# Will this change to a Trainium2 kernel pass its check?

The kernel runs 3 model parts in a row (lintf, moonenc, read2) on the 8 cores of one Trainium2 chip. It is written with Tile and Bass and kept as a source tree under src/, which a build step joins into one file. The check builds it, runs it in the instruction-level simulator with the race detector on, and compares the outputs with a reference. The source before the change passes.

## The change

~~~diff
--- a/src/lintf/layer.py
+++ b/src/lintf/layer.py
@@ -41,7 +41,7 @@
     with exchange.open_(k, 2, t.part[1]) as cc:
         send_tiles(k, cc, t.part[1], t.yq)
 def total(k, t):
-    return other.Total(k, t)
+    other.total(k, t)
 def keep_rows(k, t):
     rows = k.nc.dram_tensor("y0_mine", [96, 1024], BF)
     for y0, cols in zip(t.y0, (slice(0, FIRST), slice(FIRST, WIDTH))):
--- a/src/lintf/rest.py
+++ b/src/lintf/rest.py
@@ -1,5 +1,5 @@
 from src.common.arena import PSUM
-from src.common.core import counts
+from src.common.core import counts, touch, whole
 from src.common.products import product
 from src.lintf import finish
 from src.lintf.config import FIRST, HALF, TILES
@@ -27,18 +27,15 @@
         done[(k.e3, self.count)] = [t.hidT, t.w_dn, *(t.yq[i] for i in sorted(tiles)), *(k.banks[b] for b in BANKS)]
         if self.x is not None:
             done[(k.e1, 1)] = [self.x, t.y0[0]]
-class Total:
-    def __init__(self, k, t):
-        self.k, self.t = k, t
-    def fill(self):
+def total(k, t):
+    done = {}
+    with k.tc.tile_critical(name="lintf_rest", done=done):
+        touch(k.nc.vector, t.y0[1])
         for h in range(2):
-            finish.total(self.k, self.t, 1, h, BANKS[h]).then_inc(self.k.e2, 1)
-    def after(self):
-        for h in range(2):
-            self.k.nc.vector.wait_ge(self.k.e2, h + 1)
-            finish.add(self.k, self.t, 1, h, BANKS[h]).then_inc(self.k.e3, 1)
-    def end(self, done):
-        k, t = self.k, self.t
-        counts(done, (k.e2, 2))
-        done[(k.e3, 2)] = [t.y0[1], t.part[1], t.res, k.const.ones, k.const.b_mdown, k.const.ident, *(k.banks[b] for b in BANKS)]
+            finish.total(k, t, 1, h, BANKS[h]).then_inc(k.mm, 1)
+            k.nc.vector.wait_ge(k.mm, h + 1)
+            finish.add(k, t, 1, h, BANKS[h]).then_inc(k.mm_d, 1)
+        counts(done, (k.mm, 2))
+        done[(k.mm_d, 2)] = [t.y0[1], t.part[1], t.res, k.const.ones, k.const.b_mdown, k.const.ident, *(k.banks[b] for b in BANKS)]
+        whole(done)
 
--- a/src/moonenc/norm.py
+++ b/src/moonenc/norm.py
@@ -25,8 +25,6 @@
         put.then_inc((k.flip_a, k.flip_d)[g], 1)
     if beside:
         beside.after()
-    else:
-        warm.inline(k, PSUM["idle"], 2)
 def ready(k, left_a, left_d):
     k.nc.tensor.wait_ge(k.flip_a, left_a + 1)
     k.nc.tensor.wait_ge(k.flip_d, left_d + 1)
--- a/src/read2/gate.py
+++ b/src/read2/gate.py
@@ -1,18 +1,22 @@
 from src.common.arena import PSUM
-from src.common import constants, flips
+from src.common import constants, flips, warm
 from src.common.core import Act, Alu, counts, touch, whole
 from src.common.products import product
 from src.read2 import roots
 from src.read2.config import HID, KT, rows_of
-def fold(k, t):
-    done, gain = {}, constants.column(k, "read2_g_m")
-    with k.tc.tile_critical(name="read_fold", done=done):
+class Fold:
+    def __init__(self, k, t):
+        self.k, self.t = k, t
+    def fill(self):
+        warm.inline(self.k, PSUM["idle"], 13)
+    def after(self):
+        k, t, gain = self.k, self.t, constants.column(self.k, "read2_g_m")
         for kk in range(KT):
             n, w = rows_of(kk), t.w_gu[:, kk].rearrange("p j n -> p (j n)")
-            put = k.nc.gpsimd.tensor_scalar(w[:n], w[:n], gain[:n, kk:kk + 1], None, op0=Alu.mult)
-        k.nc.gpsimd.memset(t.hf[:, KT - 1:, :], 0.0).then_inc(k.e0, 1)
-        done[(k.e0, 1)] = [t.w_gu, t.hf, k.const.cols]
-        whole(done)
+            put = k.nc.vector.tensor_scalar(w[:n], w[:n], gain[:n, kk:kk + 1], None, op0=Alu.mult)
+        put.then_inc(k.e3, 1)
+    def end(self, done):
+        done[(self.k.e3, 1)] = [self.t.w_gu, self.k.const.cols]
 def hidden(k, t):
     nc, ps = k.nc, k.banks[PSUM["read.gate"]]
     roots.squares(k, t, t.xA[:])
--- a/src/read2/layer.py
+++ b/src/read2/layer.py
@@ -2,7 +2,7 @@
 from src.common.core import BF
 from src.read2 import enter, gate, gather, merge, readout
 def fold(k, t):
-    gate.fold(k, t)
+    return gate.Fold(k, t)
 def clear(k, t):
     merge.clear(k, t)
 def enter_and_share(k, t, x):
--- a/src/read2/merge.py
+++ b/src/read2/merge.py
@@ -1,15 +1,16 @@
 from src.common.arena import PSUM
 from src.common import flips, softmax, warm
 from src.common.core import Alu, AX, counts, touch, whole
-from src.read2.config import WIDTH
+from src.read2.config import KT, WIDTH
 BANKS = PSUM["read.merge"]
 def clear(k, t):
     done = {}
     with k.tc.tile_critical(name="read_clear", done=done):
         for one in t.oA:
             k.nc.gpsimd.memset(one[:], 0.0)
+        k.nc.gpsimd.memset(t.hf[:, KT - 1:, :], 0.0)
         k.nc.gpsimd.memset(t.stA[:], 1.0).then_inc(k.e0, 1)
-        done[(k.e0, 1)] = [*t.oA, t.stA]
+        done[(k.e0, 1)] = [*t.oA, t.stA, t.hf]
         whole(done)
 def weights(k, t):
     nc = k.nc
--- a/src/schedule.py
+++ b/src/schedule.py
@@ -42,17 +42,17 @@
     moonenc.attend_and_share(k, mt, 0, 4)
     table.run(k, rt, 4)
     moonenc.finish(k, mt, 0, 0, lintf.rest(k, lt, 6))
-    lintf.share_rest(k, lt)
     n = weights.run("load_table5", n, moonenc_plan.qkvo_loads(mt, ins, 1) + dn1 + tables[:2] + tables[5:], pace=4)
-    moonenc.enter_and_share(k, mt, 1, mt.x, lintf.total(k, lt))
-    y0 = lintf.keep_rows(k, lt)
+    moonenc.enter_and_share(k, mt, 1, mt.x)
     table.run(k, rt, 0)
     moonenc.attend_and_share(k, mt, 1, 4)
     table.run(k, rt, 1)
-    moonenc.finish(k, mt, 1, 0)
     n = weights.run("load_read", n, read2_plan.mlp_loads(rt, ins), pace=5)
-    read2.fold(k, rt)
+    moonenc.finish(k, mt, 1, 0, read2.fold(k, rt))
+    lintf.share_rest(k, lt)
     read2.enter_and_share(k, rt, mt.x)
+    lintf.total(k, lt)
+    y0 = lintf.keep_rows(k, lt)
     read2.clear(k, rt)
     moonenc.round_rows(k, mt)
     read2.gate_and_share(k, rt)
~~~

## Review

The diff moves lintf.share_rest, lintf.total and keep_rows later in src/schedule.py and makes read2.fold a beside object of moonenc.finish. What order of calls stands around those hunks, and which plans and loads come before and after them?

~~~text
$ cat -n src/schedule.py | sed -n '1,75p'
1	from src.common import constants, core, norms, own, stream
2	from src.lintf import fold
3	from src.lintf import layer as lintf
4	from src.lintf import plan as lintf_plan
5	from src.moonenc import layer as moonenc
6	from src.moonenc import plan as moonenc_plan
7	from src.read2 import layer as read2
8	from src.read2 import plan as read2_plan
9	from src.read2 import table
10	def run(tc, ins, outs):
11	    k = core.Core(tc)
12	    k.const, k.norm, k.own = constants.place(k), norms.place(k), own.place(k)
13	    lt, mt, rt = lintf_plan.place(k), moonenc_plan.place(k), read2_plan.place(k)
14	    with tc.manual_schedule():
15	        program(k, lt, mt, rt, ins, outs)
16	    k.close()
17	def program(k, lt, mt, rt, ins, outs):
18	    weights = stream.Stream(k)
19	    tables = read2_plan.table_loads(rt, ins)
20	    n = weights.run("load_first", 0, lintf_plan.first_loads(lt, ins), queues=lintf_plan.FIRST_QUEUES)
21	    norms.prepare(k)
22	    constants.prepare(k)
23	    fold.selectors(k, lt)
24	    own.prepare(k)
25	    small = constants.late_loads(k.const, ins) + moonenc_plan.angle_loads(mt, ins)
26	    n = weights.run("load_lintf", n, lintf_plan.later_loads(lt, ins) + moonenc_plan.qkvo_loads(mt, ins, 0) + small)
27	    lintf.attend_and_share(k, lt)
28	    constants.turn_late(k)
29	    lintf.fold_up(k, lt, 5)
30	    lintf.project_and_share(k, lt)
31	    moonenc.heads(k, mt)
32	    moonenc.tables(k, mt)
33	    (up0, dn0), (up1, dn1) = (moonenc_plan.mlp_loads(mt, ins, l) for l in range(2))
34	    n = weights.run("load_moon0", n, up0 + dn0 + tables[2:3], pace=1)
35	    lintf.expand_and_share(k, lt, 10)
36	    table.run(k, rt, 2)
37	    lintf.finish(k, lt)
38	    n = weights.run("load_table3", n, tables[3:5], pace=2)
39	    moonenc.enter_and_share(k, mt, 0, lt.y0[0], lintf.rest(k, lt, 0, mt.x))
40	    table.run(k, rt, 3)
41	    n = weights.run("load_moon1", n, up1, pace=3)
42	    moonenc.attend_and_share(k, mt, 0, 4)
43	    table.run(k, rt, 4)
44	    moonenc.finish(k, mt, 0, 0, lintf.rest(k, lt, 6))
45	    lintf.share_rest(k, lt)
46	    n = weights.run("load_table5", n, moonenc_plan.qkvo_loads(mt, ins, 1) + dn1 + tables[:2] + tables[5:], pace=4)
47	    moonenc.enter_and_share(k, mt, 1, mt.x, lintf.total(k, lt))
48	    y0 = lintf.keep_rows(k, lt)
49	    table.run(k, rt, 0)
50	    moonenc.attend_and_share(k, mt, 1, 4)
51	    table.run(k, rt, 1)
52	    moonenc.finish(k, mt, 1, 0)
53	    n = weights.run("load_read", n, read2_plan.mlp_loads(rt, ins), pace=5)
54	    read2.fold(k, rt)
55	    read2.enter_and_share(k, rt, mt.x)
56	    read2.clear(k, rt)
57	    moonenc.round_rows(k, mt)
58	    read2.gate_and_share(k, rt)
59	    table.run(k, rt, 5)
60	    read2.sum_and_share(k, rt)
61	    halves = [(y0[:, 512 * c:512 * c + 512], outs[0][:, 512 * c:512 * c + 512]) for c in range(2)]
62	    read2.read_and_share(k, rt, halves, (mt.y1[:], outs[1]), 7)
63	    read2.finish(k, rt, outs[2], 30)
~~~

The calls show share_rest moving from line 45, before load_table5 at line 46, to after load_read at line 53, with total and keep_rows behind it. lintf_plan.place at line 13 places lintf's tiles. Where do yq, y0, part and res lie, and which of them share bytes with others?

~~~text
$ cat -n src/lintf/plan.py | sed -n '1,62p'
1	from src.common.core import BF, F32
2	def place(k):
3	    t = k.arena.place_all("lintf", [
4	        *((f"x{i}", "table", 2048 * i, (128, 1024), BF) for i in range(6)),
5	        ("xT", "table", 12288, (128, 8, 768), BF),
6	        *((f"w_{n}", "table", 24576 + 2048 * j, (128, 8, 128), BF) for j, n in enumerate("qkv")),
7	        ("high", "table", 30720, (6, 384), BF),
8	        ("pairs", "table", 31488, (6, 384), BF),
9	        ("rows", "table", 32256, (6, 6, 128), BF),
10	        ("six", "table", 33792, (128, 6, 6), BF),
11	        ("b6", "table", 33888, (128, 8, 6), BF),
12	        ("sel", "table", 34016, (128, 12), BF), ("low", "table", 34048, (6, 1), F32), ("one", "table", 34080, (128, 1), F32),
13	        ("e", "table", 39936, (128, 3, 256), F32),
14	        ("w_g", "table", 43008, (128, 8, 3, 128), BF),
15	        ("qk", "table", 33792 + 320, (128, 3, 384), BF),
16	        ("g_row", "table", 36864, (1, 1024), BF), ("b_row", "table", 50688, (1, 1024), BF), ("b_qkv", "table", 52736, (1, 384), BF),
17	        ("state", "table", 53504, (128, 2, 65), BF),
18	        ("g_cols", "const", 1440, (128, 8), F32),
19	        ("w_o", "flip", 0, (128, 8, 1024), BF),
20	        ("w_up", "flip", 16384, (128, 8, 512), BF),
21	        ("b_up", "flip", 54272, (128, 4), F32),
22	        ("w_dn", "moon", 54912, (128, 4, 1024), BF),
23	        *((f"h2A{c}", "flip", 32768 + 3072 * c, (128, 8, 2, 96), BF) for c in range(4)),
24	        ("hidT", "table", 0, (128, 4, 6, 128), BF),
25	        ("part0", "flip", 0, (96, 8, 416), BF), ("part1", "flip", 6656, (96, 8, 608), BF),
26	        ("sT", "live", 0, (128, 6, 2, 256), BF),
27	        ("qkT", "live", 6144, (128, 3, 768), BF),
28	        *((f"yp{i}", "live", 2048 * i, (128, 416), BF) for i in range(6)),
29	        *((f"yq{i}", "table", 46080 + 1216 * i, (128, 608), BF) for i in range(6)),
30	        ("va", "flip", 51200, (128, 6, 2, 65), BF),
31	        ("mix", "live", 13856, (128, 6, 128), BF),
32	        ("mixT", "mail", 0, (128, 8, 6, 16), BF),
33	        ("mixA", "mail", 1856, (128, 8, 96), BF),
34	        ("res", "live", 13856, (96, 1024), F32),
35	        *((f"h2T{c}", "mail", 384 * c, (128, 2, 96), BF) for c in range(4)),
36	        ("h2", "live", 19616, (96, 1024), BF),
37	        ("y0_0", "flip", 16384, (96, 416), BF), ("y0_1", "flip", 17216, (96, 608), BF),
38	    ])
39	    t.x = [getattr(t, f"x{i}") for i in range(6)]
40	    t.w = [t.w_q, t.w_k, t.w_v]
41	    t.y0 = [t.y0_0, t.y0_1]
42	    t.h2A, t.h2T = [t.h2A0, t.h2A1, t.h2A2, t.h2A3], [t.h2T0, t.h2T1, t.h2T2, t.h2T3]
43	    t.yp, t.yq = ([getattr(t, f"{name}{i}") for i in range(6)] for name in ("yp", "yq"))
44	    t.part = [t.part0, t.part1]
45	    return t
46	def first_loads(t, ins):
47	    rows = [(t.g_row, t.g_row[:], ins["lintf_g_a"].rearrange("(o n) -> o n", o=1)), (t.b_row, t.b_row[:], ins["lintf_b_a"].rearrange("(o n) -> o n", o=1))]
48	    x = [(t.x[i], t.x[i][:], ins["lintf_x"][128 * i:128 * i + 128, :]) for i in range(6)]
49	    w = [(t.w[j], t.w[j][:], ins["lintf_w_" + n].rearrange("(p k) n -> p k n", p=128)) for j, n in enumerate("qkv")]
50	    own = [(t.b_qkv, t.b_qkv[:, 128 * j:128 * j + 128], ins["lintf_b_" + n].rearrange("(o n) -> o n", o=1)) for j, n in enumerate("qkv")]
51	    return [*rows, w[0], w[1], w[2], x[1], x[0], *own, *x[2:]]
52	FIRST_QUEUES = (0, 1, 0, 1, 0, 1) + 8 * (0,)
53	def later_loads(t, ins):
54	    loads = []
55	    for w, n, order, parts in ((t.w_o, "w_o", "(k p)", 4), (t.w_up, "w_mup", "(p k)", 2), (t.w_dn, "w_mdown", "(k p)", 2)):
56	        src = ins["lintf_" + n].rearrange(f"{order} n -> p k n", p=128)
57	        step = src.shape[1] // parts
58	        loads += [(w, w[:, c * step:(c + 1) * step, :], src[:, c * step:(c + 1) * step, :]) for c in range(parts)]
59	    return loads
~~~

Lines 25, 29, 34 and 37 place part1 at flip 6656 (8 * 608 * 2 = 9728 bytes, ending at 16384), yq at table 46080 to 53376, res at live 13856 and y0_1 at flip 17216. read2_plan.place is at schedule line 13. Where do read2's tables and mlp weights lie against yq, and where hf?

~~~text
$ cat -n src/read2/plan.py | sed -n '1,60p'
1	from src.common.core import BF, F32
2	from src.read2.config import GROUP, GROUPS, PAIRS
3	def place(k):
4	    t = k.arena.place_all("read", [
5	        *((f"tab{q}", "table", 9216 * q, (128, 8, 576), BF) for q in range(PAIRS)),
6	        *((f"wide{q}", "flip", 9216 * q, (128, 4, 1024), BF) for q in range(PAIRS)),
7	        *((f"last{q}", "flip", 9216 * q + 8192, (128, 512), BF) for q in range(PAIRS)),
8	        ("P", "moon", 0, (128, 3, 512), BF),
9	        ("PT", "moon", 3072, (128, 3, 4, 128), BF),
10	        ("acc", "moon", 6144, (128, 576), F32),
11	        ("o", "mail", 0, (128, 576), BF),
12	        ("st", "mail", 1152, (128, 2), F32),
13	        ("diag", "moon", 9600, (128, 8, 128), BF),
14	        ("w_gu", "moon", 16640, (128, 5, 2, 192), BF),
15	        ("w_dn", "moon", 20480, (96, 2, 640), BF),
16	        ("x2", "moon", 23040, (16, 640), BF),
17	        ("sg", "moon", 24320, (128, 192), F32),
18	        ("hid", "moon", 25088, (128, 192), BF),
19	        ("hidT", "moon", 25472, (96, 2, 128), BF),
20	        ("xT", "mail", 1664, (128, 5, 16), BF),
21	        ("xA", "mail", 1856, (128, 8, 5, 16), BF),
22	        ("xK", "moon", 27424, (128, 5, 128), BF),
23	        ("sq", "moon", 28704, (128, 5, 128), BF),
24	        ("yT", "mail", 0, (128, 8, 5, 16), BF),
25	        ("yA", "moon", 31264, (128, 8, 5, 16), BF),
26	        ("z", "moon", 32544, (128, 5, 16), F32),
27	        ("zT", "mail", 1664, (128, 5, 16), BF),
28	        ("hA", "mail", 1856, (128, 8, 5, 16), BF),
29	        ("hf", "moon", 34304, (128, 6, 128), BF),
30	        ("mx", "moon", 35840, (128, GROUPS), F32),
31	        ("sums", "moon", 35904, (128, GROUPS), F32),
32	        ("neg", "moon", 35968, (128, 4), F32),
33	        ("alpha", "moon", 36000, (128, 4), F32),
34	        ("wt", "moon", 36128, (128, 8), F32),
35	        ("all", "moon", 36160, (128, 8), F32),
36	        ("tiny", "moon", 36192, (128, 4), F32),
37	        ("ms", "moon", 36224, (128, 1), F32),
38	        ("rstd", "moon", 36256, (128, 1), F32),
39	        *((f"oA{g}", "moon", 41600 + 2304 * g, (128, 2, 576), BF) for g in range(4)),
40	        ("stA", "moon", 50816, (128, 8, 2), F32),
41	        ("res", "mail", 0, (128, 576), BF),
42	    ])
43	    t.oA = [getattr(t, f"oA{g}") for g in range(4)]
44	    for name in ("tab", "wide", "last"):
45	        setattr(t, name, [getattr(t, f"{name}{q}") for q in range(PAIRS)])
46	    return t
47	def mlp_loads(t, ins):
48	    out = []
49	    for j, n in enumerate(("w_gate", "w_up")):
50	        src = ins["read2_" + n]
51	        out.append((t.w_gu, t.w_gu[:, :4, j, :], src[:512].rearrange("(k p) n -> p k n", p=128)))
52	        out.append((t.w_gu, t.w_gu[:64, 4, j, :], src[512:]))
53	    src = ins["read2_w_down"].rearrange("(k p) n -> p k n", p=96)
54	    return out + [(t.w_dn, t.w_dn[:, :, :576], src), (t.w_dn, t.w_dn[:, :, 576:], src[:, :, 512:])]
55	def table_loads(t, ins):
56	    rows = 2 * GROUP
57	    return [(t.tab[q], t.tab[q][:], ins["read2_table"][rows * q:rows * q + rows].rearrange("(p b) n -> p b n", p=128)) for q in range(PAIRS)]
~~~

Line 5 places tab5 at table 46080 to 55296, over all of yq (46080 to 53376). Line 6 places wide0 at flip 0 to 8192 and wide1 at 9216 to 17408, over part1; last1 starts at 17408 in y0_1. schedule.py calls table.run at lines 49, 51 and 59: which tiles does it write, and when?

~~~text
$ cat -n src/read2/table.py | sed -n '1,50p'
1	from src.common.arena import PSUM
2	from src.common.core import counts, whole
3	def flip(k, t, q, b, base):
4	    if b >= 4:
5	        k.nc.tensor.wait_ge((k.flip_a, k.flip_d)[b % 2], b // 2 - 1)
6	    bank = k.half(base + b % 4)
7	    for kk in range(4):
8	        put = k.nc.tensor.transpose(bank[:, 128 * kk:128 * kk + 128], t.tab[q][:, b, 128 * kk:128 * kk + 128], k.const.ident[:])
9	    put.then_inc(k.flip, 1)
10	def keep(k, t, q, b, base):
11	    engine, event = ((k.nc.scalar, k.flip_a), (k.nc.vector, k.flip_d))[b % 2]
12	    engine.wait_ge(k.flip, b + 1)
13	    src = k.half(base + b % 4)[:, :512].rearrange("p (k v) -> p k v", k=4)
14	    (engine.tensor_copy if b % 2 else engine.copy)(t.wide[q][:, :, 128 * b:128 * b + 128], src).then_inc(event, 1)
15	def last(k, t, q, base):
16	    nc, bank = k.nc, k.half(base)
17	    nc.tensor.wait_ge(k.flip_a, 3)
18	    for b in range(4):
19	        for g in range(2):
20	            put = nc.tensor.transpose(bank[64 * g:64 * g + 64, 128 * b:128 * b + 128], t.tab[q][:, 4 * g + b, 512:], k.const.ident[:])
21	    put.then_inc(k.flip, 1)
22	    nc.scalar.wait_ge(k.flip, 9)
23	    nc.scalar.copy(t.last[q][:], bank[:, :512]).then_inc(k.flip_a, 1)
24	def run(k, t, q):
25	    done, b, base = {}, k.banks, PSUM["table"][0]
26	    with k.tc.tile_critical(name=f"table{q}", done=done):
27	        for n in range(8):
28	            flip(k, t, q, n, base)
29	            keep(k, t, q, n, base)
30	        last(k, t, q, base)
31	        counts(done, (k.flip, 9))
32	        done[(k.flip_a, 5)] = [t.tab[q], k.const.ident, t.wide[q], t.last[q], *b[base:base + 4]]
33	        done[(k.flip_d, 4)] = [t.wide[q], b[base + 1], b[base + 3]]
34	        whole(done)
~~~

place_all of k.arena, called at line 3 of lintf's plan and line 4 of read2's, puts tab5 and yq in table, and part1, y0_1, wide0, wide1 and last1 in flip. Where in src is place_all defined, and which lines of it handle two tiles that share bytes?

~~~text
$ grep -rnE 'place_all|class Arena|overlap|release|tile_release' src
src/common/arena.py:34:class Arena:
src/common/arena.py:50:    def place_all(self, prefix, rows):
src/common/constants.py:14:    return k.arena.place_all("const", [
src/common/exchange.py:33:def release(cc, n, *buffers):
src/common/exchange.py:34:    return cc.remote_sem_update_broadcast(cc.sems[n], release=[b[:] for b in buffers]).ins.remote_sem_inc()
src/common/exchange.py:43:    credit = release(cc, first + 2, slot)
src/common/norms.py:3:    return k.arena.place_all("norm", [
src/moonenc/plan.py:13:    return k.arena.place_all("moon", rows + [
src/read2/plan.py:4:    t = k.arena.place_all("read", [
src/lintf/plan.py:3:    t = k.arena.place_all("lintf", [
~~~

Table lines 14 and 23 write wide[q] and last[q], and run(0) and run(1) now precede share_rest. Hazards: (a) tab5 over yq, (b) part1 and y0_1 against wide0, wide1, last1, (c) counts on k.mm, (d) hf, w_gu. Grep points to src/common/arena.py:34-50: how does place_all give overlapping tiles their memory?

~~~text
$ cat -n src/common/arena.py | sed -n '1,80p'
1	from concourse import mybir
2	BF, F32 = mybir.dt.bfloat16, mybir.dt.float32
3	SIZE = {BF: 2, F32: 4}
4	REGIONS = {
5	    "const": (0, 6400),
6	    "mail": (6400, 3392),
7	    "moon": (9792, 66560),
8	    "table": (76352, 55296),
9	    "flip": (131648, 55296),
10	    "live": (186944, 25888),
11	}
12	TOTAL = 212832
13	BANKS, PAIRED = 8, 4
14	PSUM = {
15	    "lintf.flip": (0, 1),
16	    "lintf.sums": (5, 6, 7, 5),
17	    "lintf.qkv": (2, 3), "lintf.heads": 5,
18	    "lintf.rows": 4,
19	    "lintf.scores": 6, "lintf.state": 7,
20	    "lintf.mix": (0, 1, 0),
21	    "lintf.project": (0, 1), "lintf.norm2": (2, 3),
22	    "lintf.up": (0, 1, 2, 3, 4, 5, 6, 7), "lintf.down": (0, 1, 2, 3),
23	    "lintf.finish": 0, "lintf.rest": (1, 6),
24	    "moon.angles": 5, "moon.norm": (7, 5), "moon.k_q": (0, 2), "moon.v": (4, 5), "moon.heads": (3, 6),
25	    "moon.scores": (0, 1),
26	    "moon.rows": 4, "moon.by_token": 7, "moon.weights": (5, 6),
27	    "moon.mix": (7, 0, 2),
28	    "moon.project": 0, "moon.up": (1, 2, 3), "moon.down": 4,
29	    "read.enter": 0, "read.gate": 0, "read.roots": (1, 5), "read.hid": 2, "read.down": (3, 4),
30	    "read.logits": (0, 1, 2, 3), "read.flip": (4, 5), "read.out": (6, 7), "read.merge": (0, 4),
31	    "table": (0, 1, 2, 3),
32	    "idle": 6,
33	}
34	class Arena:
35	    def __init__(self, nc):
36	        self.nc, self.base, self.placed = nc, -(-nc.sbuf_base // 32) * 32, {}
37	        self.slab = nc.sbuf_tensor("slab", [128, TOTAL // 4], F32)
38	        self.slab.__enter__()
39	    def close(self):
40	        self.slab.__exit__(None, None, None)
41	    def place(self, name, region, at, shape, dtype):
42	        first, size = REGIONS[region]
43	        need = SIZE[dtype]
44	        for n in shape[1:]:
45	            need *= n
46	        assert at % 32 == 0 and at + need <= size, f"{name}: {at} + {need} bytes in {region} ({size})"
47	        assert name not in self.placed, name
48	        self.placed[name] = self.nc.alloc_sbuf_tensor_at(name, list(shape), dtype, offset=self.base + first + at)
49	        return self.placed[name]
50	    def place_all(self, prefix, rows):
51	        out = type(prefix, (), {})()
52	        for name, region, at, shape, dtype in rows:
53	            setattr(out, name, self.place(f"{prefix}_{name}", region, at, shape, dtype))
54	        return out
~~~

Lines 41-54 fix each tile by offset and refuse a repeated name or a region overrun, without a test against another tile, so tab5 and yq share bytes. The overlap rests on alloc_sbuf_tensor_at at line 48. How do the libraries treat a tensor whose bytes another tensor has taken?

~~~text
$ grep -rnE 'alloc_sbuf_tensor_at|stale|overlap|another tensor|owner|clobber' lib/concourse
(library or docs, not printed)
~~~

Those library lines did not show how bytes taken by another tensor are treated; that remains open for the simulator. In schedule line 46, weights.run still loads tables[5:], tab5, ahead of the moved share_rest. What does stream, imported at schedule line 1, wait for before its DMAs write the tiles?

~~~text
$ cat -n src/common/stream.py | sed -n '1,60p'
1	from src.common.core import whole
2	RING = 16
3	class Stream:
4	    def __init__(self, k):
5	        self.k = k
6	        self.ring = [k.tc.alloc_semaphore(f"load{r}") for r in range(RING)]
7	    def run(self, name, first, loads, pace=0, queues=(0,)):
8	        k, done = self.k, {}
9	        with k.tc.tile_critical(name=name, done=done):
10	            if pace:
11	                k.nc.sync.wait_ge(k.pace, pace)
12	            for n, (tensor, dst, src) in enumerate(loads):
13	                slot, turn = (first + n) % RING, n // RING
14	                queue = (k.nc.sync, k.nc.scalar)[queues[n % len(queues)]]
15	                if turn:
16	                    queue.wait_ge(self.ring[slot], 16 * turn)
17	                queue.dma_start(out=dst, in_=src).then_inc(self.ring[slot], 16)
18	                done[(self.ring[slot], 16 * turn + 16)] = [tensor]
19	            whole(done)
20	        return first + len(loads)
~~~

Lines 9-19 put the loads in one tile_critical, gated at line 11 by k.pace at 4 for load_table5. What increments k.pace, what does whole add, and which lines name hf?

~~~text
$ grep -rnE '\bpace\b|def (whole|touch|counts|send_tiles|share_rest|keep_rows)|\byq\b|t\.y0|t\.part|k\.mm\b|k\.mm_d\b|read_partition|t\.hf' src
src/schedule.py:34:    n = weights.run("load_moon0", n, up0 + dn0 + tables[2:3], pace=1)
src/schedule.py:38:    n = weights.run("load_table3", n, tables[3:5], pace=2)
src/schedule.py:39:    moonenc.enter_and_share(k, mt, 0, lt.y0[0], lintf.rest(k, lt, 0, mt.x))
src/schedule.py:41:    n = weights.run("load_moon1", n, up1, pace=3)
src/schedule.py:46:    n = weights.run("load_table5", n, moonenc_plan.qkvo_loads(mt, ins, 1) + dn1 + tables[:2] + tables[5:], pace=4)
src/schedule.py:53:    n = weights.run("load_read", n, read2_plan.mlp_loads(rt, ins), pace=5)
src/common/core.py:25:        self.pace = tc.alloc_semaphore("pace")
src/common/core.py:30:def counts(done, *pairs):
src/common/core.py:33:def whole(done):
src/common/core.py:37:def touch(engine, *tensors):
src/common/stream.py:7:    def run(self, name, first, loads, pace=0, queues=(0,)):
src/common/stream.py:10:            if pace:
src/common/stream.py:11:                k.nc.sync.wait_ge(k.pace, pace)
src/moonenc/tail.py:15:        counts(done, (k.flip, 2), (k.flip_a, 1), (k.flip_d, 1), (k.mm, 5), (k.mm_a, 3))
src/moonenc/tail.py:16:        done[(k.mm, 1)] = [weight(t, "w_o", l)]
src/moonenc/tail.py:17:        done[(k.mm_d, 2)] = [
src/moonenc/weigh.py:26:    put.then_inc(k.mm, 1)
src/moonenc/weigh.py:28:    k.nc.scalar.wait_ge(k.mm, n + 1)
src/moonenc/mlp.py:13:    put.then_inc(k.mm, 1)
src/moonenc/mlp.py:16:    k.nc.scalar.wait_ge(k.mm, 2 + g)
src/moonenc/mlp.py:34:    put.then_inc(k.mm, 1)
src/moonenc/mlp.py:35:    nc.vector.wait_ge(k.mm, 5)
src/moonenc/mlp.py:36:    nc.vector.tensor_tensor(t.x[:], out, t.x[:], op=Alu.add).then_inc(k.mm_d, 1)
src/moonenc/enter.py:12:    product(k, k.banks[BANKS[n]][:OWN, :WIDTH], steps).then_inc(k.mm, 1)
src/moonenc/enter.py:28:    nc.vector.wait_ge(k.mm, 1 + n)
src/moonenc/enter.py:75:        counts(done, (k.flip, 4), (k.flip_a, 2), (k.mm, 2), (k.low, 2), (k.top, 2), (k.exp, 2), (k.val, 2))
src/moonenc/outproj.py:8:    product(k, k.banks[PSUM["moon.project"]][:OWN, :WIDTH], [(t.mixA[:, h, :], w[:, h, :]) for h in range(HEADS)]).then_inc(k.mm, 1)
src/moonenc/outproj.py:9:    nc.tensor.nop().then_inc(k.pace, 1)
src/moonenc/outproj.py:10:    nc.vector.wait_ge(k.mm, 1)
src/moonenc/outproj.py:11:    nc.vector.tensor_tensor(t.x[:], k.banks[PSUM["moon.project"]][:OWN, :WIDTH], t.x[:], op=Alu.add).then_inc(k.mm_d, 1)
src/moonenc/prepare.py:9:        product(k, bank[:96, :32], own.steps(k, [t.raw[:, i].rearrange("p j d -> p (j d)") for i in range(6)])).then_inc(k.mm, 1)
src/moonenc/prepare.py:10:        nc.scalar.wait_ge(k.mm, 1)
src/moonenc/prepare.py:17:        counts(done, (k.mm, 1))
src/moonenc/attend.py:27:                k.nc.tensor.nop().then_inc(k.pace, 1)
src/moonenc/attend.py:45:    counts(done, (k.e0, 1), (k.e1, 2), (k.score, 6), (k.score_d, 6), (k.low, 6), (k.flip, 4), (k.flip_d, 6), (k.mm, weigh.COUNT), (k.exp, weigh.COUNT),
src/read2/readout.py:14:        nc.vector.tensor_scalar(t.hf[:, kk, :], t.xK[:, kk, :], gain[:, kk:kk + 1], None, op0=Alu.mult).then_inc(k.e3, 1)
src/read2/readout.py:17:        put = nc.vector.tensor_scalar(t.hf[rows, 4 + g, :], t.xK[rows, 4, :], gain[rows, 4:5], None, op0=Alu.mult)
src/read2/readout.py:27:        k.nc.tensor.matmul(out, t.hf[:, kk, :], t.wide[q][:, kk, GROUP * g:GROUP * g + GROUP], start=kk == 0, stop=False)
src/read2/readout.py:30:    k.nc.tensor.matmul(out, t.hf[:, 4 + g, :], t.last[q][:], start=False, stop=True).then_inc(k.score, 1)
src/read2/readout.py:101:        touch(k.nc.vector, t.xK, t.hf, t.mx, t.neg, t.PT, t.acc, t.o)
(90 lines in all)
~~~

Outproj line 9 and attend line 27 increment k.pace; the list shows 40 of its 90 lines and did not show whole's body, share_rest or yq in lintf. Core.py lines 30-37 hold counts, whole and touch. Does a critical tell Tile of tensors whose bytes another tensor covers?

~~~text
$ cat -n src/common/core.py | sed -n '1,60p'
1	from concourse import mybir
2	from src.common import arena
3	BF, F32 = mybir.dt.bfloat16, mybir.dt.float32
4	Act, Alu, AX = mybir.ActivationFunctionType, mybir.AluOpType, mybir.AxisListType
5	EVENTS = (
6	    "stat", "rsq", "shift", "scaled",
7	    "flip", "flip_a", "flip_d",
8	    "mm", "mm_a", "mm_d",
9	    "low", "exp", "top",
10	    "val", "val_a",
11	    "score", "score_a", "score_d",
12	    "pv", "pv_d", "pv_a",
13	    "e0", "e1", "e2", "e3",
14	)
15	class Core:
16	    def __init__(self, tc):
17	        self.tc, self.nc = tc, tc.nc
18	        nc = self.nc
19	        self.arena = arena.Arena(nc)
20	        self.pairs = [nc.alloc_psum_tensor(f"pair{b}", [128, 1024], F32) for b in range(arena.PAIRED // 2)]
21	        single = [nc.alloc_psum_tensor(f"bank{b}", [128, 512], F32) for b in range(arena.PAIRED, arena.BANKS)]
22	        self.banks = [pair[:, 512 * h:512 * h + 512] for pair in self.pairs for h in range(2)] + [one[:] for one in single]
23	        for name in EVENTS:
24	            setattr(self, name, tc.alloc_semaphore(name))
25	        self.pace = tc.alloc_semaphore("pace")
26	    def half(self, b):
27	        return self.banks[b].bitcast(BF)
28	    def close(self):
29	        self.arena.close()
30	def counts(done, *pairs):
31	    for event, count in pairs:
32	        done.setdefault((event, count), [])
33	def whole(done):
34	    for event, tensors in done.items():
35	        handles = {str(one.name): one for one in (getattr(t, "tensor", t) for t in tensors)}
36	        done[event] = [one[:] for one in handles.values()]
37	def touch(engine, *tensors):
38	    engine.clobber_nop([engine.lower_ap(getattr(t, "tensor", t)[:]) for t in tensors])
~~~

Core.py lines 33-38 name tensors only; they did not show how Tile orders tensors that share bytes. Schedule lines 45-46 put tab5's load behind share_rest before the change. Which lines in docs say how the simulator reports a read of replaced bytes?

~~~text
$ grep -rnE 'overlap|same bytes|same address|alloc_sbuf_tensor_at|manual_schedule|uninit|unwritten|another tensor' docs
(library or docs, not printed)
~~~

The docs lines did not show the simulator's report. Load_read, gated at pace 5, now precedes finish(1), whose Fold uses w_gu. Which lines increment k.pace, under which condition, and where does moonenc run beside?

~~~text
$ grep -rnE '\.pace, 1|^            if |beside\.|outproj\.|tile_critical\(name="moon' src
src/common/stream.py:10:            if pace:
src/moonenc/norm.py:12:        beside.fill()
src/moonenc/norm.py:27:        beside.after()
src/moonenc/tail.py:12:        outproj.run(k, t, l)
src/moonenc/tail.py:21:            beside.end(done)
src/moonenc/enter.py:81:            beside.end(done)
src/moonenc/outproj.py:9:    nc.tensor.nop().then_inc(k.pace, 1)
src/moonenc/prepare.py:8:    with k.tc.tile_critical(name="moon_tables", done=done):
src/moonenc/prepare.py:23:    with k.tc.tile_critical(name="moon_heads", done=done):
src/moonenc/attend.py:26:            if l == 0:
src/moonenc/attend.py:27:                k.nc.tensor.nop().then_inc(k.pace, 1)
src/build.py:35:            if isinstance(n, ast.Name) and not isinstance(n.ctx, ast.Load):
src/build.py:37:            if isinstance(n, (ast.ExceptHandler, ast.MatchAs, ast.MatchStar)) and n.name:
src/build.py:52:            if ours and (n not in self.tree.body or getattr(n, "level", 0)):
src/build.py:54:            if ours:
src/build.py:93:            if not local(n.id) and (n.id in self.own or n.id in self.names):
src/build.py:99:            if not scopes and self.prefix:
src/build.py:172:            if n not in m.drop:
src/build.py:185:            if x not in begun and (x in m.strong or not any(needs(x, y, set()) for y in begun - set(order))):
src/lintf/layer.py:21:        outproj.run(k, t)
src/lintf/mlp.py:45:            if turn == 1:
src/lintf/mlp.py:46:                k.nc.tensor.nop().then_inc(k.pace, 1)
src/lintf/rest.py:15:            if m >= 2:
src/lintf/finish.py:22:        k.nc.tensor.nop().then_inc(k.pace, 1)
~~~

The grep showed k.pace increments in lintf/mlp.py 46, lintf/finish.py 22, attend.py 27 (layer 0) and outproj.py 9; beside runs at norm.py 12 and 27. It did not show norm's place against outproj or the entry waits of finish(1), so whether load_read's wait for pace 5 can deadlock stays open. The shared bytes decide whether the check reports a bad read.

## Verdict

1. The change moves share_rest, total and keep_rows (schedule.py 45-48) behind load_table5, table.run(0), table.run(1) and finish(1).
2. Before, share_rest sent yq ahead of tab5's load, and keep_rows copied y0 ahead of table.run(0).
3. yq: lintf/plan.py 29 places it at table 46080 to 53376; read2/plan.py 5 places tab5 at 46080 to 55296. Schedule line 46 still loads tables[5:]; the later send reads tab5's bytes. Hazard (a) likely fires.
4. y0_0: lintf/plan.py 37, flip 16384 to 17216, lies inside wide1, 9216 to 17408; y0_1 (17216 to 18432) meets wide1 and last1. table.py 14 and 23 write these before total and keep_rows. Hazard (b) likely fires.
5. part1, flip 6656 to 16384, is then received over wide0 and wide1, which readout.py 27 reads. Hazard (b) likely fires here too.
6. arena.py 48 fixes addresses without an overlap test. A race seems unlikely, and order alone does not restore the bytes.
7. Open: load_read waits for pace 5, likely from outproj.py 9 in finish(1), whose Fold needs w_gu; a wait at body entry would deadlock. Likely it sits at the vector access. k.mm counts and hf (moved to clear) are open too, with less weight.
8. Steps 3 to 5 weigh most: a read of bytes that are now another tensor's.

Forecast: bad read.

## The check

~~~text
tile_stack_lintf_moonenc_read2.py: 48 modules, 2018 lines
E   concourse.bass_interp.WorkerFailure: Worker process crashed during simulation: 1 (exit code 1), 2 (exit code 1), 3 (exit code 1), 4 (exit code 1), 5 (exit code 1), 6 (exit code 1), 7 (exit code 1), 8 (exit code 1)
E   Worker 1 raised RuntimeError: Attempt to read data for sbuf tensor timed_kernel/lintf_yq0_154 (id: 67) accessed memory that's potentially conflicting with
E     - timed_kernel/read_tab5_213 (debug: Some(OpDebugInfo(OpDebugInfoData { op_name: None, tensorizer_id: None, filename: Some("tile_stack_lintf_moonenc_read2.py"), lineno: Some(51), bass_funcname: Some("common_arena__Arena.place"), kernel_name: Some("test_tile_stack_lintf_moonenc_read2:timed_kernel"), 
E    [len(self.mem_ids) = 175]
E   caused by RuntimeError: in instruction I-2929: OpDebugInfo(OpDebugInfoData { op_name: None, tensorizer_id: None, filename: Some("tile_stack_lintf_moonenc_read2.py"), lineno: Some(384), bass_funcname: Some("common_exchange__scatter"), kernel_name: Some("test_tile_stack_lintf_moonenc_read2:timed_kernel"), 
E   (The other workers' errors are in this exception's `raised`, and on stderr.)
1 failed
~~~

## Finding the cause

The check showed that sending lintf_yq0 met read_tab5's bytes, a bad read as hazard (a). A cure by placement must also keep res, part1 and y0 alive until the later total. moonenc_plan.place from schedule line 13 holds moonenc's tiles: which of them lie in table, flip and live?

~~~text
$ cat -n src/moonenc/plan.py | sed -n '1,80p'
1	from src.common.core import BF, F32
2	from src.moonenc.config import KP
3	def place(k):
4	    rows = [(f"w_{n}{l}", "moon", 3328 * j, (KP, 4, 416), BF) for j, n in enumerate("qkv") for l in range(2)]
5	    rows += [(f"w_o{l}", "moon", 9984, (52, 8, 416), BF) for l in range(2)]
6	    for l in range(2):
7	        at = 16640 + 24960 * l
8	        rows += [
9	            (f"w_up{l}", "moon", at, (KP + 1, 4, 1664), BF),
10	            (f"w_dn{l}", "moon", at + 13312, (128, 13, 416), BF),
11	            (f"b_dn{l}", "moon", at + 24128, (1, 416), BF),
12	        ]
13	    return k.arena.place_all("moon", rows + [
14	        ("pT", "live", 0, (128, 4608), BF),
15	        ("turn", "live", 0, (96, 4, 8, 16, 2), F32),
16	        ("out", "live", 4096, (52, 8, 3, 96), BF),
17	        ("vB", "live", 4608, (52, 768), BF),
18	        ("gT", "live", 0, (128, 13, 96), BF),
19	        ("got", "live", 17952, (128, 8, 3, 96), BF),
20	        ("kB", "flip", 51200, (128, 768), BF),
21	        ("qB", "flip", 52736, (128, 768), BF),
22	        ("V", "flip", 54304, (128, 6, 53), BF),
23	        ("mix", "live", 9216, (128, 6, 52), BF),
24	        ("mixT", "live", 9856, (52, 8, 96), BF),
25	        ("hd_k", "live", 9216, (96, 8, 52), BF),
26	        ("hd_q", "live", 10048, (96, 8, 52), BF),
27	        ("mixA", "live", 11392, (52, 8, 96), BF),
28	        ("h", "live", 12928, (96, 416), BF),
29	        ("hT", "live", 24896, (128, 4, 96), BF),
30	        ("x", "live", 22848, (96, 416), F32),
31	        ("nm", "live", 24512, (128, 6), BF),
32	        ("inv", "live", 24544, (128, 6), F32),
33	        ("tab", "live", 24576, (96, 2, 16, 2), F32),
34	        ("raw", "live", 22848, (128, 6, 2, 16), BF),
35	        ("y1", "live", 12928, (96, 416), BF),
36	    ])
37	def weight(t, name, l):
38	    return getattr(t, f"{name}{l}")
39	def qkvo_loads(t, ins, l):
40	    out = []
41	    for n in "kqv":
42	        w = weight(t, f"w_{n}", l)
43	        out.append((w, w[:], ins[f"moonenc_w_{n}"][l].rearrange("(p k) n -> p k n", p=KP)))
44	    w = weight(t, "w_o", l)
45	    return out + [(w, w[:], ins["moonenc_w_o"][l].rearrange("(h e) n -> e h n", h=8))]
46	def mlp_loads(t, ins, l):
47	    up, dn, bd = (weight(t, n, l) for n in ("w_up", "w_dn", "b_dn"))
48	    return [
49	        (up, up[:KP], ins["moonenc_w_up"][l].rearrange("(p k) n -> p k n", p=KP)),
50	        (up, up[KP:, 3, :], ins["moonenc_b_up"][l].rearrange("(o n) -> o n", o=1)),
51	    ], [
52	        (dn, dn[:], ins["moonenc_w_down"][l].rearrange("(k p) n -> p k n", p=128)),
53	        (bd, bd[:], ins["moonenc_b_down"][l].rearrange("(o n) -> o n", o=1)),
54	    ]
55	def angle_loads(t, ins):
56	    return [(t.raw, t.raw[:, :, j, :], ins[n].rearrange("(i p) n -> p i n", p=128)) for j, n in enumerate(("moonenc_cos", "moonenc_sin"))]
~~~

Moonenc's rows show none in table, flip tiles from 51200 up, and live tiles apart from res at 13856 to 17952. Which lines of lintf place tiles in table, flip or live, and where does it use yq, part and y0?

~~~text
$ grep -rnE '"(table|flip|live)", [a-z0-9]|t\.(yq|part|y0|yp|res|hidT)\b' src/lintf
src/lintf/layer.py:27:    with exchange.open_(k, 2, t.part[0]) as cc:
src/lintf/layer.py:29:        send_tiles(k, cc, t.part[0], t.yp)
src/lintf/layer.py:41:    with exchange.open_(k, 2, t.part[1]) as cc:
src/lintf/layer.py:42:        send_tiles(k, cc, t.part[1], t.yq)
src/lintf/layer.py:47:    for y0, cols in zip(t.y0, (slice(0, FIRST), slice(FIRST, WIDTH))):
src/lintf/mlp.py:21:    dst = t.hidT[:, m, :, 64 * c:64 * c + 64].rearrange("p i (r a) -> p r i a", r=4)
src/lintf/mlp.py:27:    steps = [(t.hidT[:, kk, i, :], t.w_dn[:, kk, :FIRST]) for kk in range(4)]
src/lintf/mlp.py:33:    copy(t.yp[i][:], k.banks[PSUM["lintf.down"][i % 4]][:, :FIRST]).then_inc(event, 1)
src/lintf/mlp.py:37:        touch(k.nc.scalar, t.hidT, *t.yp)
src/lintf/mlp.py:38:        touch(k.nc.vector, *t.yp)
src/lintf/mlp.py:52:            done[((k.pv_a, k.pv_d)[i % 2], i // 2 + 1)] = [t.yp[i]]
src/lintf/mlp.py:54:        done[(k.pv_d, 3)] += [*t.h2A, t.w_up, t.b_up, t.hidT, t.w_dn, k.const.ident, *b]
src/lintf/plan.py:4:        *((f"x{i}", "table", 2048 * i, (128, 1024), BF) for i in range(6)),
src/lintf/plan.py:5:        ("xT", "table", 12288, (128, 8, 768), BF),
src/lintf/plan.py:6:        *((f"w_{n}", "table", 24576 + 2048 * j, (128, 8, 128), BF) for j, n in enumerate("qkv")),
src/lintf/plan.py:7:        ("high", "table", 30720, (6, 384), BF),
src/lintf/plan.py:8:        ("pairs", "table", 31488, (6, 384), BF),
src/lintf/plan.py:9:        ("rows", "table", 32256, (6, 6, 128), BF),
src/lintf/plan.py:10:        ("six", "table", 33792, (128, 6, 6), BF),
src/lintf/plan.py:11:        ("b6", "table", 33888, (128, 8, 6), BF),
src/lintf/plan.py:12:        ("sel", "table", 34016, (128, 12), BF), ("low", "table", 34048, (6, 1), F32), ("one", "table", 34080, (128, 1), F32),
src/lintf/plan.py:13:        ("e", "table", 39936, (128, 3, 256), F32),
src/lintf/plan.py:14:        ("w_g", "table", 43008, (128, 8, 3, 128), BF),
src/lintf/plan.py:15:        ("qk", "table", 33792 + 320, (128, 3, 384), BF),
src/lintf/plan.py:16:        ("g_row", "table", 36864, (1, 1024), BF), ("b_row", "table", 50688, (1, 1024), BF), ("b_qkv", "table", 52736, (1, 384), BF),
src/lintf/plan.py:17:        ("state", "table", 53504, (128, 2, 65), BF),
src/lintf/plan.py:19:        ("w_o", "flip", 0, (128, 8, 1024), BF),
src/lintf/plan.py:20:        ("w_up", "flip", 16384, (128, 8, 512), BF),
src/lintf/plan.py:21:        ("b_up", "flip", 54272, (128, 4), F32),
src/lintf/plan.py:23:        *((f"h2A{c}", "flip", 32768 + 3072 * c, (128, 8, 2, 96), BF) for c in range(4)),
src/lintf/plan.py:24:        ("hidT", "table", 0, (128, 4, 6, 128), BF),
src/lintf/plan.py:25:        ("part0", "flip", 0, (96, 8, 416), BF), ("part1", "flip", 6656, (96, 8, 608), BF),
src/lintf/plan.py:26:        ("sT", "live", 0, (128, 6, 2, 256), BF),
src/lintf/plan.py:27:        ("qkT", "live", 6144, (128, 3, 768), BF),
src/lintf/plan.py:28:        *((f"yp{i}", "live", 2048 * i, (128, 416), BF) for i in range(6)),
src/lintf/plan.py:29:        *((f"yq{i}", "table", 46080 + 1216 * i, (128, 608), BF) for i in range(6)),
src/lintf/plan.py:30:        ("va", "flip", 51200, (128, 6, 2, 65), BF),
src/lintf/plan.py:31:        ("mix", "live", 13856, (128, 6, 128), BF),
src/lintf/plan.py:34:        ("res", "live", 13856, (96, 1024), F32),
src/lintf/plan.py:36:        ("h2", "live", 19616, (96, 1024), BF),
(58 lines in all)
~~~

Besides lintf's rows, the common modules also place tiles through the arena, as arena.py's grep showed for const and norm. Do any of their lines place tiles in table, flip or live?

~~~text
$ grep -rnE '"(table|flip|live|mail|moon|const)",|\.place\(' src/common
src/common/arena.py:53:            setattr(out, name, self.place(f"{prefix}_{name}", region, at, shape, dtype))
src/common/core.py:7:    "flip", "flip_a", "flip_d",
src/common/constants.py:14:    return k.arena.place_all("const", [
src/common/constants.py:15:        ("ident", "const", 0, (128, 128), BF),
src/common/constants.py:16:        ("mask", "const", 256, (128, 256), BF),
src/common/constants.py:17:        ("ones", "const", 1472, (128, 128), BF),
src/common/constants.py:18:        ("raw", "const", 768, (ROWS, 128), BF),
src/common/constants.py:19:        ("cols", "const", 1024, (128, ROWS), F32),
src/common/constants.py:20:        ("late", "const", 1152, (128, WIDE), BF),
src/common/constants.py:21:        ("late_f", "const", 1312, (128, WIDE), F32),
src/common/constants.py:22:        ("b_o", "const", 1728, (1, 1024), BF),
src/common/constants.py:23:        ("b_mdown", "const", 3776, (1, 1024), BF),
src/common/own.py:5:    return k.arena.place("own", "flip", 45056, (128, TILES * (OWN + PART)), BF)
src/common/norms.py:4:        ("st", "const", 5824, (128, 6, 2, 6), F32),
src/common/norms.py:5:        ("mv", "const", 6112, (128, 6, 2), F32),
src/common/norms.py:6:        ("root", "const", 6176, (128, 6), F32),
src/common/norms.py:7:        ("shift", "const", 6208, (128, 6), F32),
src/common/norms.py:8:        ("power", "const", 6240, (128, 1), F32),
~~~

The printed rows give the regions; the exchange decides when remote cores may write part1. How do open_, release and scatter declare a remote write to Tile?

~~~text
$ cat -n src/common/exchange.py | sed -n '1,80p'
1	from concourse import mybir
2	from concourse.replica_groups import get_cc_xor_peer_info
3	CORES = [list(range(8))]
4	BITS = mybir.dt.uint16
5	def open_(k, sems, *buffers):
6	    return k.tc.collective(replica_groups=CORES, shared_outs=[b[:] for b in buffers], sems=sems)
7	def gather(cc, n, into, source, pattern, sent=None):
8	    return cc.remote_dma_broadcast_einops(into, source, remote_sem=cc.sems[n], repeat=pattern, local_sem=cc.sems[sent] if sent else None)
9	def scatter(cc, n, into, source, pattern, sent=None):
10	    return cc.remote_dma_broadcast_einops(into, source, remote_sem=cc.sems[n], rearrange=pattern, local_sem=cc.sems[sent] if sent else None)
11	def to_first(k, cc, *sends):
12	    peers = {}
13	    for arm in k.tc.SwitchCoreId([mybir.EngineType.Pool]):
14	        rank = arm.logical % 8
15	        for r in range(8):
16	            peers[r] = get_cc_xor_peer_info(arm.logical - rank + r, r, node_id_4=arm.node_id_4)
17	        mine = peers[rank]
18	        for sems, buffers, source in sends:
19	            group = 8 // len(buffers)
20	            cc.remote_dma(buffers[rank // group][:, rank % group].bitcast(BITS), source[:].bitcast(BITS), remote_sem=cc.sems[sems[rank // group]],
21	                          pid=mine.peer_pid, routing_id=mine.peer_routing_id, dma_engine_mask=mine.peer_dma_mask)
22	        if rank == 0:
23	            for sems, buffers, _ in sends:
24	                group = 8 // len(buffers)
25	                for g, (n, buffer) in enumerate(zip(sems, buffers)):
26	                    gain = sum(peers[r].peer_dma_mask.bit_count() for r in range(group * g, group * g + group))
27	                    cc.wait_inc(cc.sems[n], gain, acquire=[buffer[:]])
28	def arrived(cc, n, gain, *buffers):
29	    cc.wait_inc(cc.sems[n], gain, acquire=[b[:] for b in buffers])
30	def left(k, cc, n, sends, *sources):
31	    cc.wait_inc(cc.sems[n], sends * k.nc.gpsimd.remote_dma_broadcast_local_sem_inc, acquire_for_writing=[s[:] for s in sources],
32	                block_collective=True)
33	def release(cc, n, *buffers):
34	    return cc.remote_sem_update_broadcast(cc.sems[n], release=[b[:] for b in buffers]).ins.remote_sem_inc()
35	def credited(cc, n, gain):
36	    cc.wait_inc(cc.sems[n], gain, block_collective=True)
37	def rows_in_pieces(k, cc, first, slot, pieces, other, room):
38	    views = [view(slot, source) for source, _ in pieces]
39	    arrived(cc, first, gather(cc, first, views[0], pieces[0][0], "R p n -> S R p n"), slot)
40	    beside = view(room, other[0])
41	    arrived(cc, first + 1, gather(cc, first + 1, beside, other[0], "R p n -> S R p n"), room)
42	    store_rows(k, views[0], pieces[0][1])
43	    credit = release(cc, first + 2, slot)
44	    store_rows(k, beside, other[1])
45	    credited(cc, first + 2, credit)
46	    arrived(cc, first + 3, gather(cc, first + 3, views[1], pieces[1][0], "R p n -> S R p n"), slot)
47	    store_rows(k, views[1], pieces[1][1])
48	def view(slot, source):
49	    rows, width = source.shape
50	    return slot.rearrange("r n -> (r n)")[:8 * rows * width].rearrange("(r p n) -> r p n", r=8, p=rows)
51	def store_rows(k, every, out):
52	    rows = out.rearrange("(i r a) n -> i r a n", i=6, r=8)
53	    for i in range(6):
54	        k.nc.sync.dma_start(out=rows[i], in_=every[:, 16 * i:16 * i + 16, :])
~~~

Own.py line 5 places own in flip at 45056; exchange.py shows remote writes declared as shared_outs to Tile. Which of y0[0], y0[1], part and res does lintf/finish.py read or write, and where is y0[1] first written?

~~~text
$ cat -n src/lintf/finish.py | sed -n '1,40p'
1	from src.common.arena import PSUM
2	from src.common.core import Alu, counts, touch, whole
3	from src.common.products import product, row_of_ones
4	from src.lintf.config import FIRST, HALF, OWN
5	BANK = PSUM["lintf.finish"]
6	def columns(c, h):
7	    if c == 0:
8	        return slice(0, FIRST), slice(0, FIRST)
9	    return slice(FIRST + HALF * h, FIRST + HALF * h + HALF), slice(HALF * h, HALF * h + HALF)
10	def total(k, t, c, h, bank):
11	    cols, mine = columns(c, h)
12	    parts = [(k.const.ident[:OWN, :OWN], t.part[c][:, r, mine]) for r in range(8)]
13	    return product(k, k.banks[bank][:OWN, :mine.stop - mine.start], [row_of_ones(k, OWN, k.const.b_mdown[:, cols]), *parts])
14	def add(k, t, c, h, bank):
15	    cols, mine = columns(c, h)
16	    return k.nc.vector.tensor_tensor(t.y0[c][:, mine], k.banks[bank][:OWN, :mine.stop - mine.start], t.res[:, cols], op=Alu.add)
17	def first(k, t):
18	    done = {}
19	    with k.tc.tile_critical(name="lintf_finish", done=done):
20	        touch(k.nc.vector, t.y0[0])
21	        total(k, t, 0, 0, BANK).then_inc(k.mm, 1)
22	        k.nc.tensor.nop().then_inc(k.pace, 1)
23	        k.nc.vector.wait_ge(k.mm, 1)
24	        add(k, t, 0, 0, BANK).then_inc(k.mm_d, 1)
25	        counts(done, (k.mm, 1))
26	        done[(k.mm_d, 1)] = [t.y0[0], t.part[0], t.res, k.const.ones, k.const.b_mdown, k.const.ident, k.banks[BANK]]
27	        whole(done)
~~~

First writers matter for yq too, which the diff shows in rest's done list. Which products of lintf/rest.py write yq, and which hidT or w_dn bytes do they read?

~~~text
$ cat -n src/lintf/rest.py | sed -n '1,45p'
1	from src.common.arena import PSUM
2	from src.common.core import counts, touch, whole
3	from src.common.products import product
4	from src.lintf import finish
5	from src.lintf.config import FIRST, HALF, TILES
6	BANKS = PSUM["lintf.rest"]
7	class Groups:
8	    def __init__(self, k, t, first, x=None):
9	        self.k, self.t, self.first, self.x, self.count = k, t, first, x, TILES
10	    def fill(self):
11	        k, t = self.k, self.t
12	        for m in range(self.count):
13	            i, h = divmod(self.first + m, 2)
14	            bank, cols = k.banks[BANKS[m % 2]][:, :HALF], slice(FIRST + HALF * h, FIRST + HALF * h + HALF)
15	            if m >= 2:
16	                k.nc.tensor.wait_ge(k.e3, m - 1)
17	            product(k, bank, [(t.hidT[:, kk, i, :], t.w_dn[:, kk, cols]) for kk in range(4)]).then_inc(k.e2, 1)
18	            k.nc.scalar.wait_ge(k.e2, m + 1)
19	            k.nc.scalar.copy(t.yq[i][:, HALF * h:HALF * h + HALF], bank).then_inc(k.e3, 1)
20	    def after(self):
21	        if self.x is not None:
22	            self.k.nc.scalar.copy(self.x[:], self.t.y0[0][:]).then_inc(self.k.e1, 1)
23	    def end(self, done):
24	        k, t = self.k, self.t
25	        counts(done, (k.e2, self.count))
26	        tiles = {(self.first + m) // 2 for m in range(self.count)}
27	        done[(k.e3, self.count)] = [t.hidT, t.w_dn, *(t.yq[i] for i in sorted(tiles)), *(k.banks[b] for b in BANKS)]
28	        if self.x is not None:
29	            done[(k.e1, 1)] = [self.x, t.y0[0]]
30	def total(k, t):
31	    done = {}
32	    with k.tc.tile_critical(name="lintf_rest", done=done):
33	        touch(k.nc.vector, t.y0[1])
34	        for h in range(2):
35	            finish.total(k, t, 1, h, BANKS[h]).then_inc(k.mm, 1)
36	            k.nc.vector.wait_ge(k.mm, h + 1)
37	            finish.add(k, t, 1, h, BANKS[h]).then_inc(k.mm_d, 1)
38	        counts(done, (k.mm, 2))
39	        done[(k.mm_d, 2)] = [t.y0[1], t.part[1], t.res, k.const.ones, k.const.b_mdown, k.const.ident, *(k.banks[b] for b in BANKS)]
40	        whole(done)
~~~

The moved read2.fold runs in finish(1), whose body lies in moonenc/tail.py. In which order do outproj and beside stand there?

~~~text
$ cat -n src/moonenc/tail.py | sed -n '1,40p'
1	from src.common import norms, warm
2	from src.common.core import counts, touch, whole
3	from src.moonenc import mlp, outproj
4	from src.moonenc.plan import weight
5	def run(k, t, l, idle, beside=None):
6	    done, c, b = {}, k.const, k.banks
7	    with k.tc.tile_critical(name=f"moon_tail{l}", done=done):
8	        touch(k.nc.vector, t.x, t.h, t.hT)
9	        touch(k.nc.scalar, t.hT, t.gT)
10	        touch(k.nc.gpsimd, k.norm.root)
11	        warm.inline(k, 4, idle)
12	        outproj.run(k, t, l)
13	        mlp.run(k, t, l, beside)
14	        more = norms.finish(k, done, 1)
15	        counts(done, (k.flip, 2), (k.flip_a, 1), (k.flip_d, 1), (k.mm, 5), (k.mm_a, 3))
16	        done[(k.mm, 1)] = [weight(t, "w_o", l)]
17	        done[(k.mm_d, 2)] = [
18	            t.x, t.h, t.hT, t.mixA, t.gT, *(weight(t, n, l) for n in ("w_up", "w_dn", "b_dn")), c.ident, c.late_f, c.ones, *b, *more,
19	        ]
20	        if beside:
21	            beside.end(done)
22	        whole(done)
~~~

Finish.py lines 16-24 and rest.py lines 17-37 showed y0[0] written in lintf_finish, yq filled by rest, and y0[1] written in the later total; tail.py lines 12-13 put outproj ahead of the mlp that takes Fold. Tables 2 to 4 have been flipped by then. Can yq, part1 and y0 lie on their bytes?

The message names lintf_yq0 read against read_tab5. In src/lintf/plan.py line 29 puts yq at table 46080, and src/read2/plan.py line 5 puts tab5 at 9216 * 5 = 46080. The change moves lintf.share_rest in src/schedule.py behind load_table5, which loads tables[5:], so the send reads bytes that tab5 has taken. The same move takes total and keep_rows behind table.run(0) and table.run(1), which write wide0, wide1 and last1 on the bytes that part1 and y0 share with them in flip (lines 25 and 37). The tables 2, 3 and 4, at table 18432 to 46080, are flipped by schedule lines 36, 40 and 43. Run(2) precedes y0_0 and yq, and run(3) and run(4) precede part1 and y0_1, so their bytes can hold these tiles.

~~~diff
--- a/src/lintf/plan.py
+++ b/src/lintf/plan.py
@@ -22,11 +22,11 @@
         ("w_dn", "moon", 54912, (128, 4, 1024), BF),
         *((f"h2A{c}", "flip", 32768 + 3072 * c, (128, 8, 2, 96), BF) for c in range(4)),
         ("hidT", "table", 0, (128, 4, 6, 128), BF),
-        ("part0", "flip", 0, (96, 8, 416), BF), ("part1", "flip", 6656, (96, 8, 608), BF),
+        ("part0", "flip", 0, (96, 8, 416), BF), ("part1", "table", 27648, (96, 8, 608), BF),
         ("sT", "live", 0, (128, 6, 2, 256), BF),
         ("qkT", "live", 6144, (128, 3, 768), BF),
         *((f"yp{i}", "live", 2048 * i, (128, 416), BF) for i in range(6)),
-        *((f"yq{i}", "table", 46080 + 1216 * i, (128, 608), BF) for i in range(6)),
+        *((f"yq{i}", "table", 18432 + 1216 * i, (128, 608), BF) for i in range(6)),
         ("va", "flip", 51200, (128, 6, 2, 65), BF),
         ("mix", "live", 13856, (128, 6, 128), BF),
         ("mixT", "mail", 0, (128, 8, 6, 16), BF),
@@ -34,7 +34,7 @@
         ("res", "live", 13856, (96, 1024), F32),
         *((f"h2T{c}", "mail", 384 * c, (128, 2, 96), BF) for c in range(4)),
         ("h2", "live", 19616, (96, 1024), BF),
-        ("y0_0", "flip", 16384, (96, 416), BF), ("y0_1", "flip", 17216, (96, 608), BF),
+        ("y0_0", "table", 25728, (96, 416), BF), ("y0_1", "table", 37376, (96, 608), BF),
     ])
     t.x = [getattr(t, f"x{i}") for i in range(6)]
     t.w = [t.w_q, t.w_k, t.w_v]
~~~

The check likely passes: yq, y0_0, part1 and y0_1 then lie on bytes of tables 2 to 4 after those were flipped, and tab5, wide0 and wide1 no longer meet them. The wait of load_read for pace 5 remains the main doubt.

~~~text
tile_stack_lintf_moonenc_read2.py: 48 modules, 2018 lines
E   concourse.bass_interp.WorkerFailure: Worker process crashed during simulation: 1 (exit code 1), 2 (exit code 1), 3 (exit code 1), 4 (exit code 1), 5 (exit code 1), 6 (exit code 1), 7 (exit code 1), 8 (exit code 1)
E   Worker 1 raised RuntimeError: Attempt to read data for sbuf tensor timed_kernel/read_tab2_210 (id: 123) accessed memory that's potentially conflicting with
E     - timed_kernel/lintf_yq0_154 (debug: Some(OpDebugInfo(OpDebugInfoData { op_name: None, tensorizer_id: None, filename: Some("tile_stack_lintf_moonenc_read2.py"), lineno: Some(51), bass_funcname: Some("common_arena__Arena.place"), kernel_name: Some("test_tile_stack_lintf_moonenc_read2:timed_kernel"), 
E    [len(self.mem_ids) = 175]
E   caused by RuntimeError: in instruction I-3365: OpDebugInfo(OpDebugInfoData { op_name: None, tensorizer_id: None, filename: Some("tile_stack_lintf_moonenc_read2.py"), lineno: Some(1730), bass_funcname: Some("read2_readout__read"), kernel_name: Some("test_tile_stack_lintf_moonenc_read2:timed_kernel"), 
E   (The other workers' errors are in this exception's `raised`, and on stderr.)
1 failed
~~~

The check showed that readout still reads tab2 after its flip, so tab2's bytes are not free to hold yq; tab5's load can wait instead, and flip bytes ahead of moonenc's kB at 51200 may hold y0. Where does own, placed at flip 45056, end?

~~~text
$ cat -n src/common/own.py | sed -n '1,40p'
1	import concourse.bass as bass
2	from src.common.core import BF
3	TILES, PART, OWN = 6, 16, 96
4	def place(k):
5	    return k.arena.place("own", "flip", 45056, (128, TILES * (OWN + PART)), BF)
6	def prepare(k):
7	    pool, pid = k.nc.gpsimd, k.nc.gpsimd.partition_id()
8	    pool.memset(k.own[:], 0.0)
9	    mine = k.const.ident[:, bass.ds(pid * PART, PART)].unsqueeze(1).to_broadcast([128, TILES, PART])
10	    pool.tensor_copy(k.own[:].rearrange("p (i m) -> p i m", i=TILES)[:, :, :PART], mine)
11	def steps(k, tiles):
12	    return [(k.own[:, OWN * i:OWN * i + OWN], tile) for i, tile in enumerate(tiles)]
~~~

The end of own rests on the constants that own.py's line 5 uses, TILES, OWN and PART. What are their values, and which tiles does read2's enter write between share_rest and total?

~~~text
$ grep -rnE '^(TILES|OWN|PART|.*OWN, .*=|.*\bPART\b.*=)|done\[.*(t\.xK|t\.x2|t\.xA)|own\.place|import .*\b(OWN|PART)\b' src
src/schedule.py:12:    k.const, k.norm, k.own = constants.place(k), norms.place(k), own.place(k)
src/common/own.py:3:TILES, PART, OWN = 6, 16, 96
src/moonenc/norm.py:3:from src.moonenc.config import EPS, KP, KT, OWN
src/moonenc/config.py:3:OWN, WIDTH = 96, 416
src/moonenc/mlp.py:5:from src.moonenc.config import GROUPS, KP, KT, OWN, WIDTH
src/moonenc/enter.py:6:from src.moonenc.config import HEAD, HEADS, KP, KT, OWN, TURN, WIDTH
src/moonenc/enter.py:25:    nc, z = k.nc, k.banks[BANKS[n]][:OWN, :WIDTH].rearrange("p (h e) -> p h e", h=HEADS)[:, :, :TURN]
src/moonenc/enter.py:39:    z = k.banks[BANKS[n]][:OWN, :WIDTH].rearrange("p (h e) -> p h e", h=HEADS)
src/moonenc/outproj.py:4:from src.moonenc.config import HEADS, OWN, WIDTH
src/moonenc/outproj.py:11:    nc.vector.tensor_tensor(t.x[:], k.banks[PSUM["moon.project"]][:OWN, :WIDTH], t.x[:], op=Alu.add).then_inc(k.mm_d, 1)
src/read2/config.py:4:OWN, TOKENS = 16, 128
src/read2/gate.py:68:        done[(k.pv_d, 1)] = [t.yT, t.xA, t.xK, t.w_gu, t.sg, t.hid, t.hidT, k.const.ident, b[0], b[2], b[3], *more]
src/read2/enter.py:4:from src.read2.config import KT, LAST, OWN, WIDTH
src/read2/enter.py:20:        done[(k.flip_d, 1)] = [t.xT, t.x2, x, c.ident, b[0]]
src/lintf/config.py:4:TILES = 6
src/lintf/config.py:7:OWN = 96
src/lintf/outproj.py:5:from src.lintf.config import EPS, KT, OWN
src/lintf/outproj.py:11:        product(k, k.banks[BANKS[c]][:OWN, :], steps, last=False)
src/lintf/outproj.py:13:        product(k, k.banks[BANKS[c]][:OWN, :], [(t.mixA[:, r, :], t.w_o[:, r, cols]) for r in range(8)], first=False).then_inc(k.mm, 1)
src/lintf/finish.py:4:from src.lintf.config import FIRST, HALF, OWN
src/lintf/finish.py:16:    return k.nc.vector.tensor_tensor(t.y0[c][:, mine], k.banks[bank][:OWN, :mine.stop - mine.start], t.res[:, cols], op=Alu.add)
~~~

Part1 might move to moon bytes that moonenc's weights hold first, where a remote core might write early. Which lines of the Tile collective say how shared_outs wait for the receiver's earlier accesses?

~~~text
$ grep -rnE shared_outs lib/concourse/tile.py
(library or docs, not printed)
~~~

Own.py lines 3-5 give 6 * 112 * 2 = 1344 bytes, so own ends at flip 46400 and moonenc's kB starts at 51200. The grep showed read2's enter naming xT and x2; the lines of tile.py did not show the receiver's wait. Can layer 0's dead weight bytes hold part1 while tab5 loads after the send?

The message names read_tab2, read by read2_readout, against lintf_yq0: readout needs tab2 after its flip, so table 18432 cannot hold yq. The origin remains the move of share_rest, total and keep_rows in src/schedule.py past the load of tables[5:] and the runs of tables 0 and 1. The cure returns yq to table 46080 and loads tab5 after the send, still long before table.run(5). y0_0 and y0_1 go to flip 46400 to 48448, between own's end and kB at 51200, under wide5, which run(5) writes after keep_rows. part1 goes to moon 31872 to 41600 (8 * 608 * 2 = 9728), over w_dn0 and b_dn0, whose last use is finish(0); read2's hf and z there come after total.

~~~diff
--- a/src/lintf/plan.py
+++ b/src/lintf/plan.py
@@ -22,11 +22,11 @@
         ("w_dn", "moon", 54912, (128, 4, 1024), BF),
         *((f"h2A{c}", "flip", 32768 + 3072 * c, (128, 8, 2, 96), BF) for c in range(4)),
         ("hidT", "table", 0, (128, 4, 6, 128), BF),
-        ("part0", "flip", 0, (96, 8, 416), BF), ("part1", "table", 27648, (96, 8, 608), BF),
+        ("part0", "flip", 0, (96, 8, 416), BF), ("part1", "moon", 31872, (96, 8, 608), BF),
         ("sT", "live", 0, (128, 6, 2, 256), BF),
         ("qkT", "live", 6144, (128, 3, 768), BF),
         *((f"yp{i}", "live", 2048 * i, (128, 416), BF) for i in range(6)),
-        *((f"yq{i}", "table", 18432 + 1216 * i, (128, 608), BF) for i in range(6)),
+        *((f"yq{i}", "table", 46080 + 1216 * i, (128, 608), BF) for i in range(6)),
         ("va", "flip", 51200, (128, 6, 2, 65), BF),
         ("mix", "live", 13856, (128, 6, 128), BF),
         ("mixT", "mail", 0, (128, 8, 6, 16), BF),
@@ -34,7 +34,7 @@
         ("res", "live", 13856, (96, 1024), F32),
         *((f"h2T{c}", "mail", 384 * c, (128, 2, 96), BF) for c in range(4)),
         ("h2", "live", 19616, (96, 1024), BF),
-        ("y0_0", "table", 25728, (96, 416), BF), ("y0_1", "table", 37376, (96, 608), BF),
+        ("y0_0", "flip", 46400, (96, 416), BF), ("y0_1", "flip", 47232, (96, 608), BF),
     ])
     t.x = [getattr(t, f"x{i}") for i in range(6)]
     t.w = [t.w_q, t.w_k, t.w_v]
--- a/src/schedule.py
+++ b/src/schedule.py
@@ -42,7 +42,7 @@
     moonenc.attend_and_share(k, mt, 0, 4)
     table.run(k, rt, 4)
     moonenc.finish(k, mt, 0, 0, lintf.rest(k, lt, 6))
-    n = weights.run("load_table5", n, moonenc_plan.qkvo_loads(mt, ins, 1) + dn1 + tables[:2] + tables[5:], pace=4)
+    n = weights.run("load_moon2", n, moonenc_plan.qkvo_loads(mt, ins, 1) + dn1 + tables[:2], pace=4)
     moonenc.enter_and_share(k, mt, 1, mt.x)
     table.run(k, rt, 0)
     moonenc.attend_and_share(k, mt, 1, 4)
@@ -50,6 +50,7 @@
     n = weights.run("load_read", n, read2_plan.mlp_loads(rt, ins), pace=5)
     moonenc.finish(k, mt, 1, 0, read2.fold(k, rt))
     lintf.share_rest(k, lt)
+    n = weights.run("load_table5", n, tables[5:])
     read2.enter_and_share(k, rt, mt.x)
     lintf.total(k, lt)
     y0 = lintf.keep_rows(k, lt)
~~~

The check likely passes: the send of yq precedes tab5's load, y0 stays clear of wide0 and wide1, part1 lies on layer 0 weights that are no longer read, and tables 0 to 4 keep their bytes for readout.

~~~text
tile_stack_lintf_moonenc_read2.py: 48 modules, 2019 lines
Relative error of output 0 in the simulator: 2.978e-03
Relative error of output 1 in the simulator: 3.474e-03
Relative error of output 2 in the simulator: 1.018e-02
1 passed
~~~

The fix was run again with one part left out at a time (lines of the changed kernel):
- src/lintf/plan.py:25: needed; without it: E   concourse.bass_interp.WorkerFailure: Worker process crashed during simulation: 1 (exit code 1), 2 (exit code 1), 3 (exit code 1), 4 (exit code 1), 5 (exit code 1), 6 (exit code 1), 8 (exit code 1)
- src/lintf/plan.py:37: needed; without it: E   concourse.bass_interp.WorkerFailure: Worker process crashed during simulation: 2 (exit code 1), 4 (exit code 1), 5 (exit code 1), 8 (exit code 1)
- src/schedule.py:45: needed; without it: E   concourse.bass_interp.WorkerFailure: Worker process crashed during simulation: 2 (exit code 1), 6 (exit code 1)
- src/schedule.py:53: needed; without it: E   concourse.bass_interp.WorkerFailure: Worker process crashed during simulation: 1 (exit code 1), 2 (exit code 1), 3 (exit code 1), 4 (exit code 1), 5 (exit code 1), 6 (exit code 1), 7 (exit code 1)

## Why

The change moves share_rest in src/schedule.py behind load_table5, which loads tables[5:]. src/lintf/plan.py places yq at table 46080, where src/read2/plan.py places tab5; the first check named lintf_yq0, read in common_exchange__scatter, against read_tab5. In flip, part1 and y0 meet wide0, wide1 and last1, which table.run(0) and table.run(1) now write before share_rest, total and keep_rows. With either plan line of the fix left out the run crashed, but those printed messages name no tile, so they do not isolate these overlaps.

The first try slipped in taking tables 2 to 4 as free once flipped: read2_readout still reads tab2, and that run named it against lintf_yq0.

To carry away: with yq and tab5 on the same bytes, sending yq ahead of tab5's load held, and sending it after that load failed.

Read before the verdict: src/schedule.py:1-75, src/lintf/plan.py:1-62, src/read2/plan.py:1-60, src/read2/table.py:1-50, src/common/arena.py:1-80, src/common/stream.py:1-60, src/common/core.py:1-60.
